# Will this change to a Trainium2 kernel pass its check?

The kernel runs 3 model parts in a row (unet, mamba780, pythia1b) on the 8 cores of one Trainium2 chip. It is written with Tile and Bass and kept as a source tree under src/, which a build step joins into one file. The check builds it, runs it in the instruction-level simulator with the race detector on, and compares the outputs with a reference. The source before the change passes.

## The change

~~~diff
--- a/src/mamba/rows.py
+++ b/src/mamba/rows.py
@@ -19,8 +19,8 @@
         freed.append(s.act.up(A.copy(out=part[:, 2 * n : 2 * n + 2, i, :], in_=bank[:, 0:384].rearrange("p (s c) -> p s c", c=GROUP))))
         s.act.owns(bank)
         s.pe.owns(bank)
-    s.pe.owns(yg, wo)
-    s.act.owns(part)
+    s.pe.done(yg, wo)
+    s.act.done(part)
 def finish(k, pid):
     nc, a = k.nc, k.arena
     V, tot, total, y1s = nc.vector, a["ma.tot"], a["ma.sum"], a["ma.y1s"]
--- a/src/pythia/load.py
+++ b/src/pythia/load.py
@@ -13,16 +13,16 @@
 def cache(k, ins):
     v = k.arena["py.v"]
     k.stream.load("py.v", [(v, v[:, :, :], ins["pythia1b_v_past"][:, 0, :, :].rearrange("b s e -> s b e"))])
-def attention(k, ins):
+def attention(k, ins, names):
     a = k.arena
     tiles = lambda n: ins["pythia1b_" + n][:, :].rearrange("(t p) n -> p t n", p=128)
-    k.stream.load("py.w", [(a[f"py.{n}"], a[f"py.{n}"][:, :, :], tiles(m)) for n, m in (("wq", "w_q"), ("wk", "w_k"), ("wv", "w_v"), ("wo", "w_o"))])
+    for n in names:
+        w = a["py." + n.replace("_", "")]
+        k.stream.load("py." + n, [(w, w[:, :, :], tiles(n))])
 def up(k, ins):
     w = k.arena["py.wup"]
     k.stream.load("py.wup", [(w, w[:, :, :], ins["pythia1b_w_up"][:, :].rearrange("(t p) n -> p t n", p=128))])
-def down(k, ins):
-    rows = ins["pythia1b_w_down"][:, :].rearrange("(t p) n -> p t n", p=128)
-    for i, part in enumerate((slice(0, EARLY), slice(EARLY, UP))):
-        w = k.arena[f"py.wdown{i}"]
-        k.stream.load("py.wdown", [(w, w[:, :, :], rows[:, part, :])])
+def down(k, ins, part):
+    w, rows = k.arena[f"py.wdown{part}"], ins["pythia1b_w_down"][:, :].rearrange("(t p) n -> p t n", p=128)
+    k.stream.load("py.wdown", [(w, w[:, :, :], rows[:, slice(EARLY, UP) if part else slice(0, EARLY), :])])
 
--- a/src/schedule.py
+++ b/src/schedule.py
@@ -45,6 +45,7 @@
     pythia_load.keys(k, ins)
     unet_load.output(k, ins)
     mamba_load.steps(k, ins)
+    pythia_load.cache(k, ins)
     unet_setup.columns(k)
     unet_setup.spread(k, 6, 3, 4)
     mamba_setup.vectors(k, 6)
@@ -55,25 +56,27 @@
     gate(a["un.H0b1"])
     mamba_load.inputs(k, ins)
     mamba_load.outputs(k, ins)
+    pythia_load.attention(k, ins, ("w_v", "w_o"))
     unet.attention(k)
     warm(k, "warm4", 12)
     unet.finish(k)
     pythia_setup.turn_keys(k, 0, 6)
     warm(k, "warm5", 16)
     gate(a["y0.3"])
-    pythia_load.attention(k, ins)
-    pythia_load.cache(k, ins)
+    pythia_load.attention(k, ins, ("w_q", "w_k"))
     pythia_load.up(k, ins)
     mamba.enter(k)
     unet.store(k, outs)
     mamba.body(k)
-    pythia_load.down(k, ins)
+    pythia_load.down(k, ins, 0)
     mamba.share(k)
+    gate(a["ma.pays"])
+    pythia_load.down(k, ins, 1)
     mamba.reduce(k)
     pythia.enter(k, lambda s, part: busy(k, s, (3, 8)[part]))
     pythia.project(k)
+    pythia.attention(k)
     mamba.rows_out(k)
-    pythia.attention(k)
     tc.no_sync_barrier()
     pythia.outputs(k)
     warm(k, "warm6", 18)
--- a/src/unet/attend.py
+++ b/src/unet/attend.py
@@ -1,22 +1,29 @@
 from concourse import mybir
 from src.common.tables import EXP, preload
+from src.unet import qkv
 ALU = mybir.AluOpType
 ACT = mybir.ActivationFunctionType
-UNITS = ((0, 0), (1, 0), (0, 1), (1, 1), (2, 0), (2, 1), (0, 2), (1, 2), (0, 3), (1, 3))
+UNITS = ((0, 0), (1, 0), (0, 1), (1, 1), (0, 2), (1, 2), (2, 0), (2, 1), (0, 3), (1, 3))
 SCORE, TURN, OUT, MIX = (0, 1, 2), (3, 4), (5, 6), 7
 N = len(UNITS)
-def run(k):
+def run(k, H):
     nc, a = k.nc, k.arena
     T, A, V, bank, ident = nc.tensor, nc.scalar, nc.vector, a.bank, a["ident"]
     kT, qT, kq3, q3, v = (a["un." + n] for n in ("kT", "qT", "kq3", "q3", "v"))
     p, pT, mix, total, nmax = (a["un." + n] for n in ("p", "pT", "mix", "sum", "nmax"))
     with k.sections.open("un.attend") as s:
         preload(k, EXP)
+        ready = qkv.run(k, s, H)
+        s.act.hold(T, ready["qT"])
+        s.dve.hold(T, ready["kT"])
         scored, highest, raised, turned, copied, mixed, scaled = ([0] * N for _ in range(7))
         def score(u):
             h, i = UNITS[u]
             if u >= 3:
                 s.act.hold(T, raised[u - 3])
+            if h == 2:
+                s.aux.hold(T)
+                s.act.hold(T, ready["third"])
             q, key = (q3[:, 128 * i : 128 * i + 128], kq3[0:64, :]) if h == 2 else (qT[64 * h : 64 * h + 64, 128 * i : 128 * i + 128], kT[64 * h : 64 * h + 64, :])
             scored[u] = s.pe.up(T.matmul(bank[SCORE[u % 3]][:, :], lhsT=q, rhs=key, start=True, stop=True))
         def soften(u):
@@ -61,7 +68,7 @@
             s.dve.up(V.tensor_copy(out=out[:, :], in_=half[0:n, 0 : 128 * len(tiles)]))
             s.dve.done(out)
         pair, third = slice(0, 128), slice(128, 192)
-        after = {3: (a["un.mixsa"], pair, (0, 1)), 5: (a["un.mixs3"], third, (0, 1)), 7: (a["un.mixsb"], pair, (2,)), 9: (a["un.mixsc"], pair, (3,))}
+        after = {3: (a["un.mixsa"], pair, (0, 1)), 5: (a["un.mixsb"], pair, (2,)), 7: (a["un.mixs3"], third, (0, 1)), 9: (a["un.mixsc"], pair, (3,))}
         for u in (0, 1):
             score(u)
             soften(u)
@@ -76,5 +83,8 @@
                 if u - 1 in after:
                     send(*after[u - 1])
         s.pe.owns(kT, qT, kq3, q3, v, ident)
-        s.all_own(p, pT, mix, total, nmax, *bank)
+        s.act.owns(qT, kq3)
+        s.dve.owns(kT, v)
+        for c in (s.pe, s.act, s.dve):
+            c.owns(p, pT, mix, total, nmax, *bank)
 
--- a/src/unet/layer.py
+++ b/src/unet/layer.py
@@ -1,6 +1,5 @@
-import concourse.bass as bass
 from src.common.exchange import gather
-from src.unet import attend, conv, norm, out, qkv
+from src.unet import attend, conv, norm, out
 CHANNELS = "R (p a) c -> S (R p) a c"
 def spread(k, n, m):
     a = k.arena
@@ -20,12 +19,10 @@
     spread(k, 0, 0)
 def attention(k):
     a, tc = k.arena, k.tc
-    qkv.run(k, both(k, 0))
-    k.nc.scalar.dma_start(out=a["un.q3"][:, :], in_=a["un.kq3"][64:128, bass.ds(k.apid % 2 * 256, 256)])
-    attend.run(k)
+    attend.run(k, both(k, 0))
     third, slots = a["un.mixall3"][:, :, :].rearrange("p g (h n) -> p (g h) n", h=2), "R p n -> S p R n"
     pair = lambda t: (a[f"un.mixall{t}"][:, :, :], a[f"un.mixs{t}"][:, :], slots, None)
-    gather(tc, pair("a"), (third, a["un.mixs3"][:, :], slots, None), pair("b"), pair("c"))
+    gather(tc, pair("a"), pair("b"), (third, a["un.mixs3"][:, :], slots, None), pair("c"))
 def finish(k):
     a = k.arena
     out.run(k)
--- a/src/unet/qkv.py
+++ b/src/unet/qkv.py
@@ -1,44 +1,46 @@
+import concourse.bass as bass
 from concourse import mybir
 from src.unet.config import EOF_SCALE, ROW
 ALU = mybir.AluOpType
 ACT = mybir.ActivationFunctionType
-def run(k, H):
+def run(k, s, H):
     nc, a = k.nc, k.arena
-    T, bank = nc.tensor, a.bank
-    kT, qT, kq3, v, col = a["un.kT"], a["un.qT"], a["un.kq3"], a["un.v"], a["un.colf"]
-    with k.sections.open("un.qkv") as s:
-        made = [0] * 7
-        for side in (0, 1):
-            for b, w in enumerate((a["un.w3"], a["un.wk"], a["un.wq"])):
-                out = bank[b][:, 256 * side : 256 * side + 256]
-                for t in range(ROW):
-                    ins = T.matmul(out, lhsT=w[:, t, :], rhs=H[side][t % 2][:, t // 2, 1:257], start=t == 0, stop=t == ROW - 1)
-                if side:
-                    made[b] = s.pe.up(ins)
-                    s.pe.owns(w)
-            for i in (2 * side, 2 * side + 1):
-                acc = bank[3 + i][:, 0:192]
-                for t in range(ROW):
-                    at = 1 + 128 * (i % 2)
-                    ins = T.matmul(acc, lhsT=H[side][t % 2][:, t // 2, at : at + 128], rhs=a["un.wv"][:, t, :], start=t == 0, stop=t == ROW - 1)
-                made[3 + i] = s.pe.up(ins)
-        A, V = nc.scalar, nc.vector
-        def values(i):
-            s.pe.hold(V, made[3 + i])
-            s.dve.up(V.tensor_tensor(out=v[:, i, :], in0=bank[3 + i][:, 0:192], in1=a["un.bvb"][:, :], op=ALU.add))
-        values(0)
-        values(1)
-        s.pe.hold(A, made[0])
-        s.act.up(A.activation(out=kq3[64:128, :], in_=bank[0][64:128, :], func=ACT.Identity, bias=col[64:128, 2:3], scale=EOF_SCALE))
-        s.act.up(A.activation(out=kq3[0:64, :], in_=bank[0][0:64, :], func=ACT.Identity, bias=col[0:64, 2:3], scale=1.0))
-        s.act.done(kq3)
-        s.pe.hold(A, made[1])
-        s.act.up(A.activation(out=kT[:, :], in_=bank[1][:, :], func=ACT.Identity, bias=col[:, 0:1], scale=1.0))
-        s.pe.hold(A, made[2])
-        s.act.up(A.activation(out=qT[:, :], in_=bank[2][:, :], func=ACT.Identity, bias=col[:, 1:2], scale=EOF_SCALE))
-        values(2)
-        values(3)
-        s.pe.owns(*H[0], *H[1], a["un.wv"], *bank[0:7])
-        s.act.owns(kT, qT, col, *bank[0:3])
-        s.dve.owns(v, a["un.bvb"], *bank[3:7])
+    T, bank, A, V = nc.tensor, a.bank, nc.scalar, nc.vector
+    kT, qT, kq3, q3, v, col = a["un.kT"], a["un.qT"], a["un.kq3"], a["un.q3"], a["un.v"], a["un.colf"]
+    made = [0] * 7
+    for side in (0, 1):
+        for b, w in enumerate((a["un.w3"], a["un.wk"], a["un.wq"])):
+            out = bank[b][:, 256 * side : 256 * side + 256]
+            for t in range(ROW):
+                ins = T.matmul(out, lhsT=w[:, t, :], rhs=H[side][t % 2][:, t // 2, 1:257], start=t == 0, stop=t == ROW - 1)
+            if side:
+                made[b] = s.pe.up(ins)
+                s.pe.owns(w)
+        for i in (2 * side, 2 * side + 1):
+            acc = bank[3 + i][:, 0:192]
+            for t in range(ROW):
+                at = 1 + 128 * (i % 2)
+                ins = T.matmul(acc, lhsT=H[side][t % 2][:, t // 2, at : at + 128], rhs=a["un.wv"][:, t, :], start=t == 0, stop=t == ROW - 1)
+            made[3 + i] = s.pe.up(ins)
+    def values(i):
+        s.pe.hold(V, made[3 + i])
+        return s.dve.up(V.tensor_tensor(out=v[:, i, :], in0=bank[3 + i][:, 0:192], in1=a["un.bvb"][:, :], op=ALU.add))
+    values(0)
+    values(1)
+    s.pe.hold(A, made[0])
+    s.act.up(A.activation(out=kq3[64:128, :], in_=bank[0][64:128, :], func=ACT.Identity, bias=col[64:128, 2:3], scale=EOF_SCALE))
+    s.act.chain(A)
+    s.aux.up(A.dma_start(out=q3[:, :], in_=kq3[64:128, bass.ds(k.apid % 2 * 256, 256)]), 16)
+    s.pe.hold(V, made[1])
+    s.dve.up(V.tensor_scalar(out=kT[:, :], in0=bank[1][:, :], scalar1=col[:, 0:1], scalar2=None, op0=ALU.add))
+    s.pe.hold(A, made[2])
+    n = s.act.up(A.activation(out=qT[:, :], in_=bank[2][:, :], func=ACT.Identity, bias=col[:, 1:2], scale=EOF_SCALE))
+    third = s.act.up(A.activation(out=kq3[0:64, :], in_=bank[0][0:64, :], func=ACT.Identity, bias=col[0:64, 2:3], scale=1.0))
+    values(2)
+    m = values(3)
+    s.pe.owns(*H[0], *H[1], a["un.wv"])
+    s.act.owns(col)
+    s.aux.owns(kq3, q3)
+    s.dve.owns(a["un.bvb"], col)
+    return {"qT": n, "kT": m, "third": third}
 
~~~

## Review

Nothing has been read yet beyond the change itself. This first look asks which files make up src, so that the definitions of sections, arena, stream and gates can be found.

~~~text
$ wc -l src/*
    1 src/NAME
  206 src/build.py
   43 src/common/arena.py
    9 src/common/columns.py
   61 src/common/consts.py
   14 src/common/exchange.py
   13 src/common/kit.py
   17 src/common/norm.py
   46 src/common/order.py
   28 src/common/stream.py
    4 src/common/tables.py
    9 src/common/warm.py
   15 src/main.py
   12 src/mamba/config.py
   72 src/mamba/decay.py
   26 src/mamba/layer.py
   29 src/mamba/load.py
   41 src/mamba/mix.py
   27 src/mamba/plan.py
   65 src/mamba/prep.py
   93 src/mamba/project.py
   33 src/mamba/rows.py
   30 src/mamba/setup.py
   56 src/mamba/tail.py
   62 src/pythia/attend.py
    9 src/pythia/config.py
   27 src/pythia/finish.py
   16 src/pythia/layer.py
   27 src/pythia/load.py
   41 src/pythia/mlp.py
   56 src/pythia/norm.py
   32 src/pythia/plan.py
   38 src/pythia/qkv.py
   48 src/pythia/setup.py
   81 src/schedule.py
   79 src/unet/attend.py
   10 src/unet/config.py
   42 src/unet/conv.py
   35 src/unet/layer.py
   48 src/unet/load.py
   67 src/unet/norm.py
   21 src/unet/out.py
   34 src/unet/plan.py
   43 src/unet/qkv.py
   34 src/unet/setup.py
 1800 total
~~~

The listing showed 45 files, with src/common/order.py at 46 lines. This read asks what hold, up, owns, done, all_own, chain and aux mean there, as the change leans on each of them.

~~~text
$ cat -n src/common/order.py | sed -n '1,46p'
1	from contextlib import contextmanager
2	SETS = 6
3	LINES = ("pe", "act", "dve", "pool", "aux")
4	def views(tensors):
5	    return [t[:] for t in {t.name: t for t in tensors}.values()]
6	class Count:
7	    def __init__(self, tc, name):
8	        self.sem, self.n, self.tensors, self.early = tc.alloc_semaphore(name), 0, [], {}
9	    def up(self, ins, by=1):
10	        ins.then_inc(self.sem, by)
11	        self.n += by
12	        return self.n
13	    def hold(self, engine, n=None):
14	        n = self.n if n is None else n
15	        if n > 0:
16	            engine.wait_ge(self.sem, n)
17	    def owns(self, *tensors):
18	        self.tensors += tensors
19	    def done(self, *tensors):
20	        self.early.setdefault(self.n, []).extend(tensors)
21	    def chain(self, engine):
22	        self.hold(engine)
23	class Section:
24	    def __init__(self, counts):
25	        for c in counts:
26	            c.n, c.tensors, c.early = 0, [], {}
27	        self.pe, self.act, self.dve, self.pool, self.aux = counts
28	        self.rows, self.values, self.sums = [], [], []
29	    def all_own(self, *tensors):
30	        for c in (self.pe, self.act, self.dve, self.pool, self.aux):
31	            if c.n:
32	                c.owns(*tensors)
33	class Sections:
34	    def __init__(self, tc):
35	        self.tc, self.turn = tc, 0
36	        self.sets = [[Count(tc, f"{line}{i}") for line in LINES] for i in range(SETS)]
37	    @contextmanager
38	    def open(self, name):
39	        counts = self.sets[self.turn % SETS]
40	        self.turn += 1
41	        done, s = {}, Section(counts)
42	        with self.tc.tile_critical(name=name, done=done):
43	            yield s
44	            for c in counts:
45	                for n, tensors in sorted({**c.early, **({c.n: c.early.get(c.n, []) + c.tensors} if c.n else {})}.items()):
46	                    done[(c.sem, n)] = views(tensors)
~~~

order.py lines 20, 34 to 46: done records tensors at the current count and a section's done map joins them; six sets of five semaphores rotate. This read asks the full text of src/unet/attend.py, which after the change also carries the projections, and which waits there cover the banks reused by the scores.

~~~text
$ cat -n src/unet/attend.py | sed -n '1,79p'
1	from concourse import mybir
2	from src.common.tables import EXP, preload
3	ALU = mybir.AluOpType
4	ACT = mybir.ActivationFunctionType
5	UNITS = ((0, 0), (1, 0), (0, 1), (1, 1), (2, 0), (2, 1), (0, 2), (1, 2), (0, 3), (1, 3))
6	SCORE, TURN, OUT, MIX = (0, 1, 2), (3, 4), (5, 6), 7
7	N = len(UNITS)
8	def run(k):
9	    nc, a = k.nc, k.arena
10	    T, A, V, bank, ident = nc.tensor, nc.scalar, nc.vector, a.bank, a["ident"]
11	    kT, qT, kq3, q3, v = (a["un." + n] for n in ("kT", "qT", "kq3", "q3", "v"))
12	    p, pT, mix, total, nmax = (a["un." + n] for n in ("p", "pT", "mix", "sum", "nmax"))
13	    with k.sections.open("un.attend") as s:
14	        preload(k, EXP)
15	        scored, highest, raised, turned, copied, mixed, scaled = ([0] * N for _ in range(7))
16	        def score(u):
17	            h, i = UNITS[u]
18	            if u >= 3:
19	                s.act.hold(T, raised[u - 3])
20	            q, key = (q3[:, 128 * i : 128 * i + 128], kq3[0:64, :]) if h == 2 else (qT[64 * h : 64 * h + 64, 128 * i : 128 * i + 128], kT[64 * h : 64 * h + 64, :])
21	            scored[u] = s.pe.up(T.matmul(bank[SCORE[u % 3]][:, :], lhsT=q, rhs=key, start=True, stop=True))
22	        def soften(u):
23	            s.pe.hold(V, scored[u])
24	            highest[u] = s.dve.up(V.tensor_reduce(out=nmax[:, u : u + 1], in_=bank[SCORE[u % 3]][:, :], axis=mybir.AxisListType.X, op=ALU.max, negate=True))
25	            s.dve.hold(A, highest[u])
26	            if u >= 3:
27	                s.pe.hold(A, turned[u - 3])
28	            raised[u] = s.act.up(A.activation(out=p[:, u % 3, :], in_=bank[SCORE[u % 3]][:, :], func=ACT.Exp, bias=nmax[:, u : u + 1], scale=1.0, accum_out=total[:, u : u + 1]))
29	        def turn(u):
30	            s.act.hold(T, raised[u])
31	            if u >= 2:
32	                s.act.hold(T, copied[u - 2])
33	            half = a.half(TURN[u % 2])
34	            for r in range(4):
35	                ins = T.transpose(out=half[:, 128 * r : 128 * r + 128], in_=p[:, u % 3, 128 * r : 128 * r + 128], identity=ident[:, :])
36	            turned[u] = s.pe.up(ins)
37	            s.pe.hold(A, turned[u])
38	            if u >= 3:
39	                s.pe.hold(A, mixed[u - 3])
40	            copied[u] = s.act.up(A.copy(out=pT[:, u % 3, :], in_=half[:, 0:512]))
41	        def weigh(u):
42	            h, i = UNITS[u]
43	            s.act.hold(T, copied[u])
44	            if u >= 2:
45	                s.dve.hold(T, scaled[u - 2])
46	            out = bank[OUT[u % 2]][:, 0:64]
47	            for r in range(4):
48	                ins = T.matmul(out, lhsT=pT[:, u % 3, 128 * r : 128 * r + 128], rhs=v[:, r, 64 * h : 64 * h + 64], start=r == 0, stop=r == 3)
49	            mixed[u] = s.pe.up(ins)
50	            s.act.hold(V, raised[u])
51	            s.dve.up(V.reciprocal(out=total[:, u : u + 1], in_=total[:, u : u + 1]))
52	            s.dve.chain(V)
53	            s.pe.hold(V, mixed[u])
54	            scaled[u] = s.dve.up(V.tensor_scalar(out=mix[:, i, 64 * h : 64 * h + 64], in0=out, scalar1=total[:, u : u + 1], scalar2=None, op0=ALU.mult))
55	        def send(out, cols, tiles):
56	            s.dve.hold(T)
57	            half, n = a.half(MIX), out.shape[0]
58	            for at, i in enumerate(tiles):
59	                ins = T.transpose(out=half[0:n, 128 * at : 128 * at + 128], in_=mix[:, i, cols], identity=ident[:, :])
60	            s.pe.hold(V, s.pe.up(ins))
61	            s.dve.up(V.tensor_copy(out=out[:, :], in_=half[0:n, 0 : 128 * len(tiles)]))
62	            s.dve.done(out)
63	        pair, third = slice(0, 128), slice(128, 192)
64	        after = {3: (a["un.mixsa"], pair, (0, 1)), 5: (a["un.mixs3"], third, (0, 1)), 7: (a["un.mixsb"], pair, (2,)), 9: (a["un.mixsc"], pair, (3,))}
65	        for u in (0, 1):
66	            score(u)
67	            soften(u)
68	        for u in range(N + 1):
69	            if u + 2 < N:
70	                score(u + 2)
71	                soften(u + 2)
72	            if u < N:
73	                turn(u)
74	            if u:
75	                weigh(u - 1)
76	                if u - 1 in after:
77	                    send(*after[u - 1])
78	        s.pe.owns(kT, qT, kq3, q3, v, ident)
79	        s.all_own(p, pT, mix, total, nmax, *bank)
~~~

The attend.py lines gave bank use SCORE 0 to 2, TURN 3 and 4, OUT 5 and 6, MIX 7. This read asks where the pythia plan places v, wq, wk, wv and wo, of which the change loads v, wv and wo at earlier places in the schedule.

~~~text
$ cat -n src/pythia/plan.py | sed -n '1,32p'
1	from src.common.arena import BF16, F32
2	from src.pythia.config import B, EARLY, HEAD, IN, PART, PAST, UP
3	VECTORS = (("g_a", IN), ("b_a", IN), ("g_m", IN), ("b_m", IN), ("b_o", IN), ("b_down", IN), ("b_up", UP), ("b_q", PART), ("b_k", PART), ("b_v", PART))
4	ROWS = sum(n for _, n in VECTORS)
5	def at(name):
6	    first = 0
7	    for n, rows in VECTORS:
8	        if n == name:
9	            return first, first + rows
10	        first += rows
11	def weights(a):
12	    a.pack("w3", 0, *((f"py.{n}", [128, IN, HEAD], BF16) for n in ("wq", "wk", "wv")), ("py.wo", [128, PART, 2048], BF16))
13	    a.pack("kv", 0, ("py.keys", [128, PART, B, PAST], BF16), ("py.v", [128, B, HEAD], BF16))
14	    a.pack("w3", 0, ("py.raw", [128, B, HEAD], BF16))
15	    a.pack("u", 0, ("py.wup", [128, IN, 1024], BF16))
16	    a.pack("w1", 0, ("py.wdown0", [128, EARLY, 2048], BF16), ("py.wdown1", [128, UP - EARLY, 2048], BF16))
17	    a.pack(
18	        "vec", 3200,
19	        ("py.rows", [ROWS, 128], BF16), ("py.col", [128, ROWS], F32), ("py.turn", [128, 2], BF16), ("py.bq", [128, PART], F32),
20	    )
21	def place(a):
22	    small = [128, PART, B]
23	    a.pack(
24	        "u", 59456,
25	        ("py.x2", [128, 12, B], BF16), ("py.mean", [128, B], F32), ("py.var", [128, B], F32), ("py.c", [128, IN, B], F32), ("py.cm", [128, IN, B], F32),
26	        ("py.ha", [128, IN, B], BF16), ("py.hm", [128, IN, B], BF16), ("py.q", small, BF16), ("py.k", small, BF16), ("py.vn", small, F32), ("py.kq", small, F32),
27	        ("py.sT", [128, B], F32), ("py.nm", [B, 1], F32), ("py.tot", [B, 1], F32), ("py.e", [B, PAST + 1], F32), ("py.p", [B, PAST + 1], BF16),
28	        ("py.pT", [128, B], BF16), ("py.dg", [B, B], BF16), ("py.t", small, F32), ("py.mix", small, BF16), ("py.pre", [128, UP, B], F32), ("py.hid", [128, UP, B], BF16),
29	        ("py.xb", [128, IN, B], F32), ("py.part", [128, IN, B], BF16), ("py.y", [128, IN, B], BF16),
30	    )
31	    a.pack("w2", 0, ("py.all", [128, 8, IN * B], BF16))
32	    a.pack("kv", 0, ("py.rowsout", [B, 2048], BF16))
~~~

The plan showed that py.raw shares zone w3 from offset 0 with py.wq onward, and py.v follows py.keys in kv. This read asks the values of B, HEAD, IN, PART and PAST that set the offsets.

~~~text
$ cat -n src/pythia/config.py | sed -n '1,9p'
1	B, CH, PAST = 24, 2048, 128
2	IN = CH // 128
3	HEAD = 256
4	PART = HEAD // 128
5	UP = 1024 // 128
6	EPS = 1e-5
7	SCALE = 0.0625
8	TURNED = 64
9	EARLY = 3
~~~

The order.py lines handed done to tile_critical without showing its rules. The kernel puts a DMA with a register offset inside a section. This look asks which pages of docs speak of sections, done maps, dma_start in a section and their ordering rules.

~~~text
$ grep -rnE 'tile_critical|done=' docs
(library or docs, not printed)
~~~

The docs search pointed to docs/trainium-docs/programming-models/02-tile.md lines 118 to 160. This read asks what the done map must list, when a left-out tensor is ordered, and what a body is spared.

~~~text
$ cat -n docs/trainium-docs/programming-models/02-tile.md | sed -n '116,175p'
(library or docs, not printed)
~~~

Lines 120 to 170 of 02-tile.md leave order inside a body to the kernel. In the new section score(0) fills bank 0 after hold of qT's count, while the later ACT copy of bank 0 rows 0:64 ("third") is not waited for. This look asks how docs describe race detection.

~~~text
$ grep -rnE '[Rr]ace detector|[Rr]ace detection|detect_race|happens.before|race check' docs
(library or docs, not printed)
~~~

Unit 0 is (0, 0) and takes SCORE[0], which is bank 0, so PE's order with ACT there decides. The preload now precedes the projection in one section. This read asks whether preload counts on a semaphore or touches a bank.

~~~text
$ cat -n src/common/tables.py | sed -n '1,4p'
1	SILU, EXP, LOGS = "silu_and_others", "exp_and_others", "natural_log_exp_and_others"
2	SOFTPLUS, GELU = "softplus", "gelu_apprx_tanh_and_others"
3	def preload(k, name):
4	    k.nc.scalar.preload_act_table_set(name)
~~~

The preload function adds no semaphore and touches no bank by its printed line. The docs search pointed to memories/02-psum.md lines 189 and 206, on unordered accesses of two engines to one bank and quadrant. This read asks what counts as ordered there.

~~~text
$ cat -n docs/trainium-docs/memories/02-psum.md | sed -n '180,215p'
(library or docs, not printed)
~~~

Line 206 of 02-psum.md says that the simulator's race detector raises PsumBankConflict when two engines touch the same bank and 32-partition quadrant with no order between them, whichever bytes they use. The question left is whether the unguarded bank 0 decides the check: score(0) waits for ACT count 2, while the third copy reaches count 3.

## Verdict

1. The change joins un.qkv and un.attend in one section, splits the pythia loads, gates wdown1 on ma.pays and releases yg, wo and part early.
2. Before, un.qkv listed bank 0 at its last ACT count, so Tile made un.attend's first write of bank 0 wait for that count. Between the instructions of one body Tile adds no waits (02-tile.md 118).
3. ACT now counts 1 for kq3[64:128], 2 for qT and 3 for kq3[0:64]; counts 1 and 3 read bank 0. PE holds ACT at ready["qT"], 2, and DVE at the last values. DVE waits for PE, not for ACT's third copy.
4. score(0) is unit (0, 0) in bank SCORE[0] = 0, so the h == 2 hold on third is skipped. It writes all of bank 0 while ACT may still read rows 0:64. preload has no semaphore. Nothing orders the pair; a race fires.
5. Other banks: bank 1 and banks 3 to 6 are covered by the DVE hold, bank 2 by count 2. q3 has the aux hold.
6. Early wv and wo: raw takes 24*256*2 = 12288 bytes of w3, wv starts at 2*16*256*2 = 16384: closed. py.v starts at 2*24*128*2 = 12288, behind keys: closed.
7. Open: the pays gate on the sync queue, and the order of rows_out and pythia.attention. The bank 0 race weighs most.

Forecast: data race.

## The check

~~~text
tile_stack_unet_mamba780_pythia1b.py: 43 modules, 1650 lines
E   concourse.bass_interp.WorkerRaceCondition: Worker process crashed during simulation: 1 (exit code 1), 2 (exit code 1), 3 (exit code 1), 4 (exit code 1), 5 (exit code 1), 6 (exit code 1), 7 (exit code 1), 8 (exit code 1)
E   Worker 1 raised bass_rust.PsumBankConflict: PSUM bank conflict (core 0): PE WRITE(bank0) and the earlier Activation READ(bank0) both use PSUM bank 0, partitions 0-31, and nothing orders them: the earlier instruction is Activation instruction #29 and engine PE is only synchronized with Activation instructions through #28. Two engines may not access one 2048-byte PSUM bank within the same 32-partition quadrant at the same time, reads included and whether or not their bytes overlap (here partitions 0-63 on Activation and 0-127 on PE): the bank is one single-ported RAM per partition and the hardware does not arbitrate. On trn2 the NEFF runs to completion and NRT reports TRAINIUM_NC_ERROR_TYPE_PSUM_COLLISION (NRT_EXEC_COMPLETED_WITH_ERR, code 1004), a colliding read can return corrupted data and a colliding Activation or DVE write is mostly dropped; measured for every pairing of a PE write, an Activation read or write and a DVE read or write in one block, clean across quadrants and across banks. Order the two with a semaphore wait, or put them on different banks. (neuron-cc's schedule
E   Prior Instruction I-1188 : ACT Activation out=[dt.bfloat16@timed_kernel/un_kq3_178_set:[[512, 64], [1, 512]]] in=[dt.float32@bank0_set:[[512, 64], [1, 512]], dt.float32@timed_kernel/un_colf_124_set+2:[[3, 64], [1, 1]], 1, 0] func=ActivationFunctionType.Identity  update:S[act5]++1 layer=timed_kernel
E   Current Instruction I-1195 :  PE Matmult wait:S[dve5]>=16 out=[dt.float32@bank0_set:[[512, 128], [1, 512]]] in=[dt.bfloat16@timed_kernel/un_kT_176_set:[[512, 64], [1, 512]], dt.bfloat16@timed_kernel/un_qT_177_set:[[512, 64], [1, 128]]] start_tensor_calc=True stop_tensor_calc=True tile_size=(64, 128) tile_position=(0, 0)  update:S[pe5]++1 layer=timed_kernel
E   Prior READ AP: PhysicalAccessPattern(ap=[[512, 64], [1, 512]], offset=0, dtype=dt.float32, dynamic_ap_info=None, memref='bank0', memsetref='bank0_set', shape_register=None, bass_ap=None)
E   Current WRITE AP: PhysicalAccessPattern(ap=[[512, 128], [1, 512]], offset=0, dtype=dt.float32, dynamic_ap_info=None, memref='bank0', memsetref='bank0_set', shape_register=None, bass_ap=None)
E   Prior Instruction Traceback:
E     File "test_sim_stack_unet_mamba780_pythia1b.py", line 1161, in test_tile_stack_unet_mamba780_pythia1b
E       _rtest()
E     File "test_sim_stack_unet_mamba780_pythia1b.py", line 867, in test_tile_stack_unet_mamba780_pythia1b
E       _ret = tile_stack_unet_mamba780_pythia1b_kernel(tc, ins, outs)
E     File "src/main.py:15, in tile_stack_unet_mamba780_pythia1b_kernel
E       schedule__run(tc, ins, outs)
E     File "src/schedule.py:60, in schedule__run
E       unet_layer__attention(k)
E     File "src/unet/layer.py:22, in unet_layer__attention
E       unet_attend__run(k, unet_layer__both(k, 0))
E     File "src/unet/attend.py:16, in unet_attend__run
E       ready = unet_qkv__run(k, s, H)
E     File "src/unet/qkv.py:38, in unet_qkv__run
E       third = s.act.up(A.activation(out=kq3[0:64, :], in_=bank[0][0:64, :], func=unet_qkv__ACT.Identity, bias=col[0:64, 2:3], scale=1.0))
E   Current Instruction Traceback:
E     File "test_sim_stack_unet_mamba780_pythia1b.py", line 1161, in test_tile_stack_unet_mamba780_pythia1b
E       _rtest()
E     File "test_sim_stack_unet_mamba780_pythia1b.py", line 867, in test_tile_stack_unet_mamba780_pythia1b
E       _ret = tile_stack_unet_mamba780_pythia1b_kernel(tc, ins, outs)
E     File "src/main.py:15, in tile_stack_unet_mamba780_pythia1b_kernel
E       schedule__run(tc, ins, outs)
E     File "src/schedule.py:60, in schedule__run
E       unet_layer__attention(k)
E     File "src/unet/layer.py:22, in unet_layer__attention
E       unet_attend__run(k, unet_layer__both(k, 0))
E     File "src/unet/attend.py:73, in unet_attend__run
E       score(u)
E     File "src/unet/attend.py:28, in score
E       scored[u] = s.pe.up(T.matmul(bank[unet_attend__SCORE[u % 3]][:, :], lhsT=q, rhs=key, start=True, stop=True))
E   (The other workers' errors are in this exception's `raised`, and on stderr.)
1 failed
~~~

## Finding the cause

The check raised PsumBankConflict: PE's write of bank 0 at attend.py line 28 is unordered with the ACT read at qkv.py line 38, instruction #29, while PE knows ACT through #28. The question now is whether starting the scores in banks 1 and 2, with a hold on third ahead of bank 0, lets the check pass.

The message names a PE write of bank 0 at attend.py line 28 and the earlier ACT read of bank 0, partitions 0 to 63, at qkv.py line 38. ACT makes kq3[64:128] at count 1, qT at 2 and kq3[0:64] at 3. PE waits for count 2 through ready["qT"] and for DVE at 16 of the message's wait; in this section DVE's projection copies wait for PE, not for the third ACT copy. score(0) is unit (0, 0) in SCORE[0], bank 0, and the hold on third stood under h == 2, so it was skipped. The change set it off by joining the two sections and moving the kq3[0:64] copy behind qT; before, the section edge, with bank 0 listed at ACT's last count, ordered the pair.

~~~diff
--- a/src/unet/attend.py
+++ b/src/unet/attend.py
@@ -4,7 +4,7 @@
 ALU = mybir.AluOpType
 ACT = mybir.ActivationFunctionType
 UNITS = ((0, 0), (1, 0), (0, 1), (1, 1), (0, 2), (1, 2), (2, 0), (2, 1), (0, 3), (1, 3))
-SCORE, TURN, OUT, MIX = (0, 1, 2), (3, 4), (5, 6), 7
+SCORE, TURN, OUT, MIX = (1, 2, 0), (3, 4), (5, 6), 7
 N = len(UNITS)
 def run(k, H):
     nc, a = k.nc, k.arena
@@ -21,9 +21,10 @@
             h, i = UNITS[u]
             if u >= 3:
                 s.act.hold(T, raised[u - 3])
+            if u == 2:
+                s.act.hold(T, ready["third"])
             if h == 2:
                 s.aux.hold(T)
-                s.act.hold(T, ready["third"])
             q, key = (q3[:, 128 * i : 128 * i + 128], kq3[0:64, :]) if h == 2 else (qT[64 * h : 64 * h + 64, 128 * i : 128 * i + 128], kT[64 * h : 64 * h + 64, :])
             scored[u] = s.pe.up(T.matmul(bank[SCORE[u % 3]][:, :], lhsT=q, rhs=key, start=True, stop=True))
         def soften(u):
~~~

Units 0 and 1 write banks 1 and 2, whose readers the two entry holds cover. Unit 2 writes bank 0 after the hold on third, and the h == 2 units come later on PE. The bank 0 conflict should go, and the check likely passes; the pays gate and the order of rows_out remain unproven.

~~~text
tile_stack_unet_mamba780_pythia1b.py: 43 modules, 1651 lines
Relative error of output 0 in the simulator: 3.511e-03
Relative error of output 1 in the simulator: 5.360e-03
Relative error of output 2 in the simulator: 5.964e-03
1 passed
~~~

The fix was run again with one part left out at a time (lines of the changed kernel):
- src/unet/attend.py:7: needed; without it: E   concourse.bass_interp.WorkerRaceCondition: Worker process crashed during simulation: 1 (exit code 1), 2 (exit code 1), 3 (exit code 1), 4 (exit code 1), 5 (exit code 1), 6 (exit code 1), 7 (exit c
- src/unet/attend.py:24: needed; without it: E   concourse.bass_interp.WorkerRaceCondition: Worker process crashed during simulation: 1 (exit code 1), 2 (exit code 1), 3 (exit code 1), 4 (exit code 1), 5 (exit code 1), 6 (exit code 1), 7 (exit c
- src/unet/attend.py:26: not needed, the check passes without it.

What is left of the fix, which passes:

~~~diff
--- a/src/unet/attend.py
+++ b/src/unet/attend.py
@@ -4,7 +4,7 @@
 ALU = mybir.AluOpType
 ACT = mybir.ActivationFunctionType
 UNITS = ((0, 0), (1, 0), (0, 1), (1, 1), (0, 2), (1, 2), (2, 0), (2, 1), (0, 3), (1, 3))
-SCORE, TURN, OUT, MIX = (0, 1, 2), (3, 4), (5, 6), 7
+SCORE, TURN, OUT, MIX = (1, 2, 0), (3, 4), (5, 6), 7
 N = len(UNITS)
 def run(k, H):
     nc, a = k.nc, k.arena
@@ -21,6 +21,8 @@
             h, i = UNITS[u]
             if u >= 3:
                 s.act.hold(T, raised[u - 3])
+            if u == 2:
+                s.act.hold(T, ready["third"])
             if h == 2:
                 s.aux.hold(T)
                 s.act.hold(T, ready["third"])
~~~

## Why

In the section that joins src/unet/qkv.py and src/unet/attend.py, ACT reaches count 2 at qT and count 3 at kq3[0:64], a copy that reads bank 0. PE's first score, unit (0, 0), wrote bank 0 after a hold on count 2; the hold on ready["third"] stood under h == 2. The check raised PsumBankConflict: ACT read #29, PE synchronized only through #28. With SCORE = (1, 2, 0) and a hold on ready["third"] at u == 2 it passed; with either line left out it ended in WorkerRaceCondition, the pair not printed. To carry away: PE's first score in bank 0 failed behind a count one short of ACT's last projection read there, and held behind that read's count, or in a section after the one listing bank 0 at ACT's last count.

Read before the verdict: src/common/order.py:1-46, src/unet/attend.py:1-79, src/pythia/plan.py:1-32, src/pythia/config.py:1-9, docs/trainium-docs/programming-models/02-tile.md:116-175, src/common/tables.py:1-4, docs/trainium-docs/memories/02-psum.md:180-215.
